# Will this change to a Trainium2 kernel pass its check?

The kernel runs 3 model parts in a row (starcoder3, gmlpb, pe) on the 8 cores of one Trainium2 chip. It is written with Tile and Bass and kept as a source tree under src/, which a build step joins into one file. The check builds it, runs it in the instruction-level simulator with the race detector on, and compares the outputs with a reference. The source before the change passes.

## The change

~~~diff
--- a/src/pe/mlp.py
+++ b/src/pe/mlp.py
@@ -8,9 +8,10 @@
         pe.wait(s.m["e", "w_up"], *(s.m["eh2", t] for t in range(TILES)))
         for k in range(8):
             last = pe.e.matmul(ps[:, :T], lhsT=s.ew["w_up"][:, k, m * 128 : (m + 1) * 128], rhs=s.eh2[:, k], start=k == 0, stop=k == 7)
+            if (m, k) in ((0, 7), (1, 3)):
+                steps = next(spread)
         blocks.append((b, ps[:, :T], pe.mark(last)))
-        if m < 2:
-            s.m["spread"] = next(spread)
+    s.m["spread"] = steps
     rstd, shift = s.espread[:, 0], s.espread[:, 1]
     dve.wait(*s.m["spread"], s.m["egw"])
     for m, (b, ps, done) in enumerate(blocks):
~~~

## Review

The diff moves the next(spread) calls of src/pe/mlp.py from after the marks of blocks m=0 and m=1 into the matmul loop at (m, k) of (0, 7) and (1, 3). The question for this file is what spread is, which banks the blocks hold, and which marks and waits stand around the loop.

~~~text
$ cat -n src/pe/mlp.py | sed -n '1,60p'
1	from src.common.fold import window
2	from src.common.kit import ALU, ACT
3	from src.pe.config import PIECES, T, TILES
4	def up(s, ring, spread):
5	    pe, act, dve, blocks = s.pe, s.act, s.dve, []
6	    for m in range(4):
7	        b, ps = ring.take(pe)
8	        pe.wait(s.m["e", "w_up"], *(s.m["eh2", t] for t in range(TILES)))
9	        for k in range(8):
10	            last = pe.e.matmul(ps[:, :T], lhsT=s.ew["w_up"][:, k, m * 128 : (m + 1) * 128], rhs=s.eh2[:, k], start=k == 0, stop=k == 7)
11	        blocks.append((b, ps[:, :T], pe.mark(last)))
12	        if m < 2:
13	            s.m["spread"] = next(spread)
14	    rstd, shift = s.espread[:, 0], s.espread[:, 1]
15	    dve.wait(*s.m["spread"], s.m["egw"])
16	    for m, (b, ps, done) in enumerate(blocks):
17	        i, tmp = s.etmp.take(dve)
18	        dve.wait(done)
19	        for c in [slice(128 * t, 128 * t + 128) for t in range(TILES)] if m == 3 else [slice(0, T)]:
20	            x = dve.mark(dve.e.tensor_tensor(tmp[:, 0, c], ps[:, c], rstd[:, c], ALU.mult))
21	            dve.wait(x)
22	            last = dve.mark(dve.e.scalar_tensor_tensor(tmp[:, 1, c], shift[:, c], s.egw[:, m, 0:1], tmp[:, 0, c], ALU.mult, ALU.add))
23	            act.wait(last)
24	            mark = act.mark(act.e.activation(s.ehid[:, m, c], tmp[:, 1, c], ACT.Gelu_apprx_tanh, bias=s.egw[:, m, 1:2], scale=1.0))
25	            s.m["ehid", c.start // 128] = mark
26	        ring.give(b, x)
27	        s.etmp.give(i, mark)
28	def scale(s):
29	    dve = s.dve
30	    dve.wait(s.m["e", "w_down"], s.m["els_m"], s.m["eb_down"])
31	    for k in range(4):
32	        s.m["e", "w_down"] = dve.mark(dve.e.tensor_tensor(s.ew["w_down"][:, k], s.ew["w_down"][:, k], s.elm, ALU.mult))
33	    s.m["ebd"] = dve.mark(dve.e.tensor_tensor(s.ebd, s.ebd, s.elm[:48], ALU.mult))
34	def residual(s):
35	    x = s.ex2s.rearrange("p R f -> p (R f)")
36	    s.dve.wait(s.m["ex2s"], s.m["ebd"])
37	    s.m["ex2b"] = s.dve.mark(s.dve.e.tensor_tensor(x, x, s.ebd, ALU.add))
38	def down(s, ring):
39	    pe, marks = s.pe, []
40	    for j, c in enumerate(PIECES):
41	        for t in range(TILES):
42	            b, ps = ring.take(pe)
43	            ps = ps[:, : c.stop - c.start]
44	            pe.wait(s.m["e", "w_down"], s.m["ehid", t])
45	            for k in range(4):
46	                last = pe.e.matmul(ps, lhsT=s.ehid[:, k, t * 128 : (t + 1) * 128], rhs=s.ew["w_down"][:, k, c], start=k == 0, stop=k == 3)
47	            done = pe.mark(last)
48	            clock = s.dve if t % 2 else s.act
49	            clock.wait(done, *s.m["block1_over"])
50	            out = s.epart[:, t, c]
51	            mark = clock.mark(clock.e.copy(out, ps) if clock is s.act else clock.e.tensor_copy(out, ps))
52	            ring.give(b, mark)
53	            marks.append(mark)
54	        s.m["egot", j] = s.exchange.scatter(f"edn{j}", s.egot[:, :, c], s.epart[:, :, c], "R (S p) i f -> S (R p) i f", marks)
55	def seed(s, ring):
56	    s.m["y2"] = []
57	    for c in PIECES:
58	        b, ps = ring.take(s.pe)
59	        s.pe.wait(s.m["ex2b"], s.m["comb"])
60	        s.pe.e.matmul(ps[:48, : c.stop - c.start], lhsT=s.c["ident"][:48, :48], rhs=s.ex2s.rearrange("p R f -> p (R f)")[:, c], start=True, stop=False)
~~~

Lines 4 to 13 show that spread is a generator argument, banks come from ring.take(pe), and mark follows the loop; with (0, 7) next(spread) now falls before pe.mark(last). Where are spread and mark defined, and where is spread used?

~~~text
$ grep -rnE 'spread|def mark|def wait|def take|def give|mlp\.up|ring = |ring\(|Ring\(' src
src/pe/mlp.py:4:def up(s, ring, spread):
src/pe/mlp.py:13:            s.m["spread"] = next(spread)
src/pe/mlp.py:14:    rstd, shift = s.espread[:, 0], s.espread[:, 1]
src/pe/mlp.py:15:    dve.wait(*s.m["spread"], s.m["egw"])
src/pe/order.py:60:    own_ring, out_ring, x_ring = B(0, 1), B(2, 3), B(4)
src/pe/order.py:76:    spread = out.statistics(s, [B(5), B(6)])
src/pe/order.py:80:    mlp.up(s, B(1, 2, 3, 4), spread)
src/pe/order.py:86:    y2_ring = B(2, 3, 4)
src/pe/plan.py:15:    s.etmp = Ring([region(s, "A", 21504 + 3072 * i).take(f"etmp{i}", [128, 2, T], F32) for i in range(2)])
src/pe/plan.py:20:    s.espread = under(f.at_ - f.first, "espread", [128, 2, T])
src/pe/plan.py:21:    s.exn = Ring([f.take(f"exn{i}", [128, 512]) for i in range(3)])
src/pe/plan.py:22:    s.epT = Ring([f.take(f"epT{i}", [128, TILES, 2, 128]) for i in range(2)])
src/pe/plan.py:28:    s.ehn = Ring([f.take(f"ehn{i}", [128, 128]) for i in range(2)])
src/pe/plan.py:42:    s.e_rope = [Ring([x.take(f"erope_{n}{i}", [128, T]) for i in range(2)]) for n, x in zip("sab", (q, q, r))]
src/pe/out.py:57:    steps = norm.spread(s, vals, s.ehilo, s.erows, s.espread, rings)
src/common/clock.py:14:    def wait(self, *marks):
src/common/clock.py:25:    def mark(self, ins):
src/common/clock.py:30:    def take(self, clock):
src/common/clock.py:40:    def give(self, i, *marks):
src/common/norm.py:37:def spread(s, vals, hilo, rows, out, rings):
src/common/warm.py:2:    ring = s.banks.ring(bank)
src/common/arena.py:24:    def take(self, name, shape, dtype=BF):
src/common/banks.py:6:    def ring(self, *ids):
src/common/banks.py:7:        return BankRing(self, ids)
src/common/banks.py:11:    def take(self, clock):
src/common/banks.py:18:    def give(self, i, *marks):
src/common/softmax.py:6:        self.e = Ring([region.take(f"{name}_e{i}", [128, width]) for i in range(3)])
src/common/softmax.py:7:        self.p = Ring([region.take(f"{name}_p{i}", [128, width]) for i in range(3)])
src/common/softmax.py:8:        self.c = Ring([region.take(f"{name}_c{i}", [128, 8], F32) for i in range(4)])
src/gmlp/order.py:6:    ring, big = s.banks.ring(1, 2), s.banks.ring(3, 4, 0)
src/gmlp/order.py:25:        gate.mix(s, b, s.banks.ring(1, 2, 3, 4))
src/gmlp/order.py:34:        gate.seed(s, b, s.banks.ring(0), x, ready)
src/gmlp/order.py:42:        ready = gate.leave(s, b, s.banks.ring(1, 2, 3), out)
src/star/first.py:8:    s.x = Ring([f.take(f"xin{i}", [128, D]) for i in range(4)])
src/star/norm2.py:13:    s.hn = Ring([t.take(f"hn{i}", [128, 384]) for i in range(2)])
src/star/order.py:72:    s.score_ring, s.flip_ring, s.mix_ring = B(2, 3, 4), B(5, 6), B(7)
src/star/order.py:131:    ring = B(2, 3, 4)
src/star/order.py:132:    s.down_ring = B(5, 6, 7)
src/star/attend.py:9:    s.pT = Ring([f.take(f"pT{i}", [128, 4, 3, 128]) for i in range(2)])
src/star/qkv.py:12:    s.rope_s = Ring([g.take(f"rope_s{i}", [128, 384]) for i in range(4)])
(41 lines in all)
~~~

The grep placed mark at src/common/clock.py:25 with wait at 14 and Ring.take at 30. Does mark number an instruction when it is called, and does it attach the increment to the instruction passed, so that a mark made late on an earlier matmul gets a wrong count?

~~~text
$ cat -n src/common/clock.py | sed -n '1,50p'
1	class Count:
2	    def __init__(self, tc, name):
3	        self.name, self.sem, self.n = name, tc.alloc_semaphore(name), 0
4	    def add(self, ins, by=1):
5	        ins.then_inc(self.sem, by)
6	        return self.expect(by)
7	    def expect(self, by):
8	        self.n += by
9	        return (self, self.n)
10	class Clock(Count):
11	    def __init__(self, tc, engine, name):
12	        super().__init__(tc, name)
13	        self.e, self.seen = engine, {}
14	    def wait(self, *marks):
15	        for mark in marks:
16	            if mark is None:
17	                continue
18	            if isinstance(mark, list):
19	                self.wait(*mark)
20	                continue
21	            count, n = mark
22	            if self.seen.get(count.name, 0) < n:
23	                self.e.wait_ge(count.sem, n)
24	                self.seen[count.name] = n
25	    def mark(self, ins):
26	        return self.add(ins)
27	class Ring:
28	    def __init__(self, slots):
29	        self.slots, self.credit, self.n = slots, [[] for _ in slots], 0
30	    def take(self, clock):
31	        i, slot, marks = self.open()
32	        clock.wait(*marks)
33	        return i, slot
34	    def open(self):
35	        i = self.n % len(self.slots)
36	        self.n += 1
37	        marks, self.credit[i] = self.credit[i], None
38	        assert marks is not None, "the slot's last readers come later in the program"
39	        return i, self.slots[i], marks
40	    def give(self, i, *marks):
41	        self.credit[i] = [*(self.credit[i] or []), *marks]
~~~

The grep placed norm.spread at src/common/norm.py:37, called from src/pe/out.py:57. Which PE instructions and marks does each step of that generator issue, where are its yields, and which banks does it take from rings?

~~~text
$ cat -n src/common/norm.py | sed -n '1,60p'
1	from src.common.kit import I32, ALU, AX, EPS
2	SEED, C0, C1 = float(0x5F1FFFF9), 1.68191391, 0.703952253
3	def root(s, v, y, ready):
4	    s.dve.wait(ready)
5	    s.pool.wait(s.dve.mark(s.dve.e.tensor_scalar(v, v, EPS, None, ALU.add)), s.m["half"])
6	    half = s.half[v.base_partition() : v.base_partition() + v.shape[0], : v.shape[1]]
7	    return s.pool.mark(s.pool.e.tensor_tensor(y, v, half, ALU.pow))
8	def rsqrt1(s, v, y, t, w):
9	    d = s.dve
10	    chain = lambda ins: d.wait(d.mark(ins))
11	    d.e.tensor_scalar(w[:, 0:1], v, -C1, -C1 * EPS, ALU.mult, ALU.add)
12	    d.e.tensor_scalar(w[:, 1:2], v, -0.5, -0.5 * EPS, ALU.mult, ALU.add)
13	    chain(d.e.tensor_scalar(v, v, EPS, None, ALU.add))
14	    chain(d.e.tensor_scalar(t.bitcast(I32), v.bitcast(I32), 1, None, ALU.logical_shift_right))
15	    chain(d.e.tensor_scalar(y.bitcast(I32), t.bitcast(I32), -1.0, SEED, ALU.mult, ALU.add))
16	    for i, c0 in enumerate((C0, 1.5)):
17	        chain(d.e.tensor_scalar(t, y, w[:, i : i + 1], y, ALU.mult, ALU.mult))
18	        chain(d.e.scalar_tensor_tensor(y, t, c0, y, ALU.add, ALU.mult))
19	def finish1(s, got, c, width, arrived):
20	    d = s.dve
21	    d.wait(arrived)
22	    chain = lambda ins: d.wait(d.mark(ins))
23	    chain(d.e.tensor_reduce(c[:, 0:2], got.rearrange("p R t -> p t R"), AX.X, ALU.add))
24	    chain(d.e.tensor_scalar(c[:, 0:2], c[:, 0:2], 1.0 / width, None, ALU.mult))
25	    chain(d.e.scalar_tensor_tensor(c[:, 2:3], c[:, 0:1], c[:, 0:1], c[:, 1:2], ALU.mult, ALU.subtract))
26	    chain(d.e.tensor_scalar(c[:, 2:3], c[:, 2:3], -1.0, 0.0, ALU.mult, ALU.max))
27	    rsqrt1(s, c[:, 2:3], c[:, 3:4], c[:, 4:5], c[:, 5:7])
28	def finish(s, got, tot, small, n, width, arrived):
29	    d = s.dve
30	    d.wait(arrived)
31	    d.wait(d.mark(d.e.tensor_reduce(tot, got.rearrange("p R i t -> p i t R"), AX.X, ALU.add)))
32	    d.wait(d.mark(d.e.tensor_scalar(tot, tot, 1.0 / width, None, ALU.mult)))
33	    var, y, t = (small[:, i, :n] for i in range(3))
34	    d.wait(d.mark(d.e.tensor_tensor(t, tot[:, :, 0], tot[:, :, 0], ALU.mult)))
35	    d.wait(d.mark(d.e.tensor_tensor(var, tot[:, :, 1], t, ALU.subtract)))
36	    d.wait(root(s, var, y, d.mark(d.e.tensor_scalar(var, var, 0.0, None, ALU.max))))
37	def spread(s, vals, hilo, rows, out, rings):
38	    dve, pe, act, tiles = s.dve, s.pe, s.act, vals.shape[1]
39	    dve.wait(dve.mark(dve.e.tensor_copy(hilo[:, :, :, 0], vals)))
40	    split = dve.mark(dve.e.tensor_tensor(hilo[:, :, :, 1], vals, hilo[:, :, :, 0], ALU.subtract))
41	    marks, n = [split, split], tiles * 128
42	    def evacuate(j, last, dst, src, b):
43	        clock = (dve, act)[j]
44	        clock.wait(pe.mark(last))
45	        marks[j] = clock.mark(clock.e.tensor_copy(dst, src) if clock is dve else clock.e.copy(dst, src))
46	        rings[j].give(b, marks[j])
47	    yield
48	    for j in range(2):
49	        b, ps = rings[j].take(pe)
50	        pe.wait(split)
51	        for t in range(tiles):
52	            last = pe.e.matmul(ps[:2, t * 128 : (t + 1) * 128], lhsT=hilo[:, t, j], rhs=s.c["ident"], start=True, stop=True)
53	        evacuate(j, last, rows[:, j], ps[:2, :n], b)
54	    yield
55	    for j in range(2):
56	        b, ps = rings[j].take(pe)
57	        pe.wait(marks[j])
58	        evacuate(j, pe.e.matmul(ps[:, :n], lhsT=s.c["ones"][:2, :], rhs=rows[:, j], start=True, stop=True), out[:, j], ps[:, :n], b)
59	    yield marks
~~~

The grep also placed out.statistics at src/pe/order.py:76 and norm.spread at src/pe/out.py:57. What does the generator run before its first yield, and what is passed as vals and rings?

~~~text
$ cat -n src/pe/out.py | sed -n '1,70p'
1	from src.common import norm
2	from src.common.banks import half
3	from src.common.kit import ALU, ACT
4	from src.pe.config import N, T, D, TILES
5	def tile(s, t, ring):
6	    pe, dve, act = s.pe, s.dve, s.act
7	    b, ps = ring.take(pe)
8	    o = ps[:, :128]
9	    pe.wait(s.m["e", "w_o"], s.m["emixall", t])
10	    for k in range(8):
11	        last = pe.e.matmul(o, lhsT=s.emixall[:, k, t * 128 : (t + 1) * 128], rhs=s.ew["w_o"][:, k], start=k == 0, stop=k == 7)
12	    done = pe.mark(last)
13	    slot, d = s.ehn.take(dve)
14	    dve.wait(done, s.m["els_a"], s.m["exown"])
15	    m = dve.mark(dve.e.tensor_tensor(d, o, s.els, ALU.mult))
16	    ring.give(b, m)
17	    dve.wait(m)
18	    x2 = dve.mark(dve.e.scalar_tensor_tensor(s.ex2[:, t], d, 1.0, s.exown[:, t], ALU.mult, ALU.add, accum_out=s.est[:, t, 0:1]))
19	    s.ehn.give(slot, x2)
20	    act.wait(x2, s.m.get(("ex2", t - 1)))
21	    s.m["ex2", t] = act.mark(act.e.activation(s.ejunk, s.ex2[:, t], ACT.Square, accum_out=s.est[:, t, 1:2]))
22	def send_stats(s):
23	    s.m["est"] = s.exchange.gather("est", s.egot_st, s.est, "R p i t -> S p R i t", [s.m["ex2", t] for t in range(TILES)])
24	def send_residual(s):
25	    s.m["ex2s"] = s.exchange.scatter("ex2", s.ex2s, s.ex2, "R (S p) i f -> S (i p) R f", [s.m["ex2", t] for t in range(TILES)])
26	def send_x2(s, t, ring):
27	    pe, g, c = s.pe, s.vec_at[N + "g_m"], slice(128 * t, 128 * t + 128)
28	    b, ps = ring.take(pe)
29	    pe.wait(s.m["ex2", t])
30	    done = pe.mark(pe.e.transpose(half(ps)[:, :128], s.ex2[:, t], s.c["ident"]))
31	    s.dve.wait(done)
32	    gain = s.vec_cols[:, g : g + 8][:, s.ds(s.pid["dve"], 1)]
33	    mark = s.dve.mark(s.dve.e.tensor_scalar(s.ehown[:, c], half(ps)[:, :128], gain, None, ALU.mult))
34	    ring.give(b, mark)
35	    s.m["eh2", t] = s.exchange.gather(f"eh{t}", s.eh2[:, :, c], s.ehown[:, c], "R p t -> S p R t", [mark])
36	def weight_sums(s, ring):
37	    pe, dve, g = s.pe, s.dve, s.vec_at[N + "g_m"]
38	    both = s.vec_cols[:, g : g + 16].rearrange("p (v k) -> p k v", v=2)
39	    ready = dve.mark(dve.e.tensor_copy(s.egb, both))
40	    b, ps = ring.take(pe)
41	    pe.wait(ready, s.m["e", "w_up"])
42	    for m in range(4):
43	        for k in range(8):
44	            last = pe.e.matmul(ps[:, 2 * m : 2 * m + 2], lhsT=s.ew["w_up"][:, k, m * 128 : (m + 1) * 128], rhs=s.egb[:, k], start=k == 0, stop=k == 7)
45	    done = pe.mark(last)
46	    dve.wait(done)
47	    dve.wait(dve.mark(dve.e.tensor_copy(s.egw, ps[:, :8].rearrange("p (m v) -> p m v", m=4))))
48	    ring.give(b, (dve, dve.n))
49	    u = s.vec_at[N + "b_up"]
50	    s.m["egw"] = dve.mark(dve.e.tensor_tensor(s.egw[:, :, 1], s.egw[:, :, 1], s.vec_cols[:, u : u + 4], ALU.add))
51	def statistics(s, rings):
52	    dve = s.dve
53	    norm.finish(s, s.egot_st, s.etot, s.esmall, TILES, D, s.m["est"])
54	    mean, rstd, vals = s.etot[:, :, 0], s.esmall[:, 1], s.evals
55	    dve.e.tensor_copy(vals[:, :, 0], rstd)
56	    dve.wait(dve.mark(dve.e.scalar_tensor_tensor(vals[:, :, 1], mean, -1.0, rstd, ALU.mult, ALU.mult)))
57	    steps = norm.spread(s, vals, s.ehilo, s.erows, s.espread, rings)
58	    next(steps)
59	    return steps
~~~

The grep placed the call of mlp.up with banks 1 to 4 at src/pe/order.py:80 and the spread generator with banks 5 and 6 at line 76. What runs between these two lines, and who else uses those banks around there?

~~~text
$ cat -n src/pe/order.py | sed -n '50,105p'
50	        if u == 1:
51	            qkv.turn_v(s, small)
52	        if u in (4, 6, 8):
53	            attend.product(s, u // 2 - 2, mr)
54	            attend.send(s, u // 2 - 2)
55	        if u > 5:
56	            fill(s, (2, 4, 2)[u - 6])
57	        if 2 <= u < 8:
58	            attend.turn(s, u - 2, tr)
59	    s.preload(ACT.Gelu_apprx_tanh)
60	    own_ring, out_ring, x_ring = B(0, 1), B(2, 3), B(4)
61	    fill(s, 5)
62	    down.settle(s)
63	    down.send(s, 4)
64	    out.weight_sums(s, B(4))
65	    enter.add_bias(s)
66	    for t in range(3):
67	        out.tile(s, t, out_ring)
68	        fill(s, 4)
69	        if t < 2:
70	            out.send_x2(s, t, x_ring)
71	    out.send_stats(s)
72	    out.send_x2(s, 2, x_ring)
73	    mlp.scale(s)
74	    own(3, own_ring, s.act)
75	    fill(s, 99)
76	    spread = out.statistics(s, [B(5), B(6)])
77	    down.settle(s)
78	    down.send_rows(s, 3, [s.m["eh2", 2]])
79	    down.send(s, 5, after=s.m["eh2", 2])
80	    mlp.up(s, B(1, 2, 3, 4), spread)
81	    out.send_residual(s)
82	    mlp.residual(s)
83	    own(4, own_ring, s.act)
84	    down.send_rows(s, 4)
85	    mlp.down(s, B(4, 5, 6, 7))
86	    y2_ring = B(2, 3, 4)
87	    mlp.seed(s, y2_ring)
88	    own(5, own_ring)
89	    down.send_rows(s, 5)
90	    for j, clock in enumerate((s.act, s.dve, s.act)):
91	        warm.keep(s, 2, 6)
92	        mlp.own(s, j, y2_ring, clock)
~~~

Clock.mark takes the next count when called and puts the increment on the instruction passed (clock.py:4-9, 25-26). At (0, 7) norm.spread marks both rows before the m=0 block's mark, so the two copies' waits may be met early; hazards: early reads of banks 5 and 6, and PE counts. In lib, how does then_inc treat an instruction behind the newest, and which detector rules exist?

~~~text
$ grep -rnE 'def then_inc|[Rr]ace detect|class .*Race|data race|semaphore race|race_detector|detect_race|uninit' lib/concourse
(library or docs, not printed)
~~~

The grep's printed lines named no then_inc definition, so its treatment of an earlier instruction stays open; it pointed to the race classes in lib/concourse/race_detector.pyi at lines 41 to 54 and RaceDetector at 112. What separates a data race, a semaphore race and a bank conflict there?

~~~text
$ cat -n lib/concourse/race_detector.pyi | sed -n '1,80p'
(library or docs, not printed)
~~~

Lines 41 to 50 list a plain race, a semaphore race and a bank conflict: two engines, readers too, in the same 32-partition quadrant of a PSUM bank without an order between them, or two matmuls of different row tiles that write the bank. The treatment of an increment put on an instruction behind the newest is still open. Where in lib/concourse and how is then_inc stated, and does any place refuse or move such an increment?

~~~text
$ grep -rnE 'then_inc\(self|then_inc.*(last|latest|later|already|previous|before|order)|(already|last|latest|later|previous).*then_inc|def then_' lib/concourse
(library or docs, not printed)
~~~

The grep pointed to then_inc in lib/concourse/bass_core_rust.pyi at line 123 and named no rule that refuses or moves an increment. Does the class around line 123 attach the increment to its own instruction, whichever instructions came after?

~~~text
$ cat -n lib/concourse/bass_core_rust.pyi | sed -n '85,140p'
(library or docs, not printed)
~~~

Lines 112 to 126 make then_inc a method of each instruction's own wrapper, with no rule shown that moves it, so the m=0 increment likely rides on its own matmul. B(5) and B(6) stand at order.py:76; the first grep named banks.py. How does a bank ring map banks to tensors, and which marks does PE await when it takes one?

~~~text
$ cat -n src/common/banks.py | sed -n '1,40p'
1	from src.common.kit import BF
2	class Banks:
3	    def __init__(self, arena):
4	        self.ap = [b[:, :] for b in arena.banks]
5	        self.credit = [[] for _ in self.ap]
6	    def ring(self, *ids):
7	        return BankRing(self, ids)
8	class BankRing:
9	    def __init__(self, banks, ids):
10	        self.banks, self.ids, self.n = banks, ids, 0
11	    def take(self, clock):
12	        i = self.ids[self.n % len(self.ids)]
13	        self.n += 1
14	        marks, self.banks.credit[i] = self.banks.credit[i], None
15	        assert marks is not None, "the bank's last reader comes later in the program"
16	        clock.wait(*marks)
17	        return i, self.banks.ap[i]
18	    def give(self, i, *marks):
19	        self.banks.credit[i] = [*(self.banks.credit[i] or []), *marks]
20	def half(bank):
21	    return bank.bitcast(BF)
~~~

Each bank is one tensor and PE awaits the stored credits (banks.py:4, 14-16), so a take orders PE behind earlier readers but not a new reader behind PE. Open is whether banks 5 and 6 already hold written data, which would bear on a bad read. Which rings before line 50 of src/pe/order.py use them?

~~~text
$ cat -n src/pe/order.py | sed -n '1,50p'
1	from src.common import consts, warm
2	from src.common.kit import ACT
3	from src.pe import attend, enter, mlp, out, plan, qkv
4	from src.star import down
5	from src.star.order import fill
6	def run(s):
7	    B = s.banks.ring
8	    own = lambda j, ring, clock=s.dve: down.own(s, j, range(5), ring, clock)
9	    consts.build_late(s)
10	    s.preload(ACT.Exp)
11	    qkv.tables(s, B(1, 2))
12	    own(1, s.down_ring)
13	    fill(s, 18)
14	    enter.own_columns(s, s.pid["pool"])
15	    down.settle(s)
16	    down.send(s, 2, after=s.m["all1", 0])
17	    down.load(s, 4, [s.m["all1", 0]])
18	    plan.load(s, ("w_o", "w_up"), ())
19	    plan.store_y1(s)
20	    down.load(s, 5)
21	    plan.load(s, ("w_down",), ())
22	    plan.load_scale(s, s.els, "ls_a", None)
23	    plan.load_scale(s, s.elm, "ls_m", None)
24	    plan.load_scale(s, s.ebd, "b_down", None)
25	    enter.normalise(s, [B(i) for i in (1, 2, 3, 4)])
26	    down.send_rows(s, 0)
27	    down.send_rows(s, 1)
28	    fill(s, 2)
29	    down.settle(s)
30	    down.send(s, 3)
31	    big, small = B(1, 2), B(3, 4)
32	    sr, tr, mr = B(0, 2), B(3, 4), B(1)
33	    k, q = qkv.block(s, "w_k", big), qkv.block(s, "w_q", big)
34	    qkv.evacuate(s, "w_k", k, big, small)
35	    v = qkv.block(s, "w_v", big)
36	    qkv.evacuate(s, "w_q", q, big, small)
37	    qkv.evacuate(s, "w_v", v, big, small)
38	    fill(s, 4)
39	    for u in range(9):
40	        if u < 6:
41	            attend.scores(s, u, sr)
42	            attend.start(s, u, sr)
43	            if u:
44	                fill(s, 3)
45	            else:
46	                own(2, B(1), s.act)
47	                down.send_rows(s, 2)
48	        if 1 <= u < 7:
49	            attend.finish(s, u - 1)
50	        if u == 1:
~~~

Lines 7 to 50 show B rings there of banks 0 to 4; banks 5 to 7 serve s.down_ring (star/order.py:132), used at line 12. What bank 5 holds when DVE copies early stays open, so a bad read is not excluded. Does the check report the unordered bank access?

## Verdict

1. The change moves the two spread steps into the matmul loop at (0, 7) and (1, 3).
2. Before, pe.mark(last) for block m=0 came before next(spread), so count order equalled PE program order.
3. Clock.mark adds 1 to the count when called and puts the increment on the instruction passed (clock.py:4-9, 25-26). With n the PE count beforehand, row j=0 now expects n+1, row j=1 n+2 (norm.py:44, 53) and block m=0 n+3 (mlp.py:11).
4. PE program order is block m=0's k=7 matmul, row j=0, row j=1. Each carries one increment, so n+1 arrives with the block's matmul and n+2 with row j=0's last matmul. then_inc is likely tied to its own instruction (bass_core_rust.pyi:112-126).
5. So DVE's copy of bank 5 can run before or during row j=0's matmuls, and ACT's copy of bank 6 before row j=1's. PE's wait on split (norm.py:50) and the credits at ring take (banks.py:14-16) order PE behind DVE's split and the banks' earlier readers, not the copies behind these matmuls.
6. Block m=0's n+3 is met late, which is safe; no deadlock, since three increments serve three counts.
7. At (1, 3) the step marks its own matmuls before k=4 to 7 are issued, and the block's mark goes on k=7: counts agree. Blocks use banks 1 to 4, spread 5 and 6 (order.py:76, 80), so no bank is shared.
8. The weightiest risk is the unordered PSUM read and write: a data race. A bad read of stale bank content stays open, weighed less likely.

Forecast: data race.

## The check

~~~text
tile_stack_starcoder3_gmlpb_pe.py: 40 modules, 1908 lines
E   concourse.bass_interp.WorkerRaceCondition: Worker process crashed during simulation: 2 (exit code 1), 3 (exit code 1), 4 (exit code 1), 5 (exit code 1), 6 (exit code 1), 7 (exit code 1)
E   Worker 2 raised bass_rust.PsumBankConflict: PSUM bank conflict (core 1): DVE READ(bank5) and the earlier Activation READ(bank5) both use PSUM bank 5, partitions 0-31, and nothing orders them: the earlier instruction is Activation instruction #193 and engine DVE is only synchronized with Activation instructions through #191. Two engines may not access one 2048-byte PSUM bank within the same 32-partition quadrant at the same time, reads included and whether or not their bytes overlap (here partitions 0-127 on Activation and 0-1 on DVE): the bank is one single-ported RAM per partition and the hardware does not arbitrate. On trn2 the NEFF runs to completion and NRT reports TRAINIUM_NC_ERROR_TYPE_PSUM_COLLISION (NRT_EXEC_COMPLETED_WITH_ERR, code 1004), a colliding read can return corrupted data and a colliding Activation or DVE write is mostly dropped; measured for every pairing of a PE write, an Activation read or write and a DVE read or write in one block, clean across quadrants and across banks. Order the two with a semaphore wait, or put them on different banks. (neuron-cc's sched
E   Prior Instruction I-21435 : ACT TensorCopy wait:S[pe]>=218 out=[dt.bfloat16@timed_kernel/part5_206_set+1024:[[2560, 128], [1, 512]]] in=[dt.float32@bank5_set:[[512, 128], [1, 512]]]  update:S[act]++1 layer=timed_kernel
E   Current Instruction I-24253 : DVE TensorCopy wait:S[pe]>=221 out=[dt.bfloat16@timed_kernel/erows_254_set:[[768, 2], [1, 384]]] in=[dt.float32@bank5_set:[[512, 2], [1, 384]]]  update:S[dve]++1 layer=timed_kernel
E   Prior READ AP: PhysicalAccessPattern(ap=[[512, 128], [1, 512]], offset=0, dtype=dt.float32, dynamic_ap_info=None, memref='bank5', memsetref='bank5_set', shape_register=None, bass_ap=None)
E   Current READ AP: PhysicalAccessPattern(ap=[[512, 2], [1, 384]], offset=0, dtype=dt.float32, dynamic_ap_info=None, memref='bank5', memsetref='bank5_set', shape_register=None, bass_ap=None)
E   Prior Instruction Traceback:
E     File "test_sim_stack_starcoder3_gmlpb_pe.py", line 1161, in test_tile_stack_starcoder3_gmlpb_pe
E       _rtest()
E     File "test_sim_stack_starcoder3_gmlpb_pe.py", line 867, in test_tile_stack_starcoder3_gmlpb_pe
E       _ret = tile_stack_starcoder3_gmlpb_pe_kernel(tc, ins, outs)
E     File "src/main.py:16, in tile_stack_starcoder3_gmlpb_pe_kernel
E       schedule__run(tc, {k: whole(v) for k, v in ins.items()}, [whole(o) for o in outs])
E     File "src/schedule.py:25, in schedule__run
E       pe_order__run(s)
E     File "src/pe/order.py:75, in pe_order__run
E       star_order__fill(s, 99)
E     File "src/star/order.py:196, in star_order__fill
E       next(s.bulk, None)
E     File "src/star/order.py:191, in star_order___bulk
E       star_down__settle(s)
E     File "src/star/down.py:48, in star_down__settle
E       empty()
E     File "src/star/down.py:40, in empty
E       mark = clock.mark(clock.e.copy(out, ps) if clock is s.act else clock.e.tensor_copy(out, ps))
E   Current Instruction Traceback:
E     File "test_sim_stack_starcoder3_gmlpb_pe.py", line 1161, in test_tile_stack_starcoder3_gmlpb_pe
E       _rtest()
E     File "test_sim_stack_starcoder3_gmlpb_pe.py", line 867, in test_tile_stack_starcoder3_gmlpb_pe
E       _ret = tile_stack_starcoder3_gmlpb_pe_kernel(tc, ins, outs)
E     File "src/main.py:16, in tile_stack_starcoder3_gmlpb_pe_kernel
E       schedule__run(tc, {k: whole(v) for k, v in ins.items()}, [whole(o) for o in outs])
E     File "src/schedule.py:25, in schedule__run
E       pe_order__run(s)
E     File "src/pe/order.py:80, in pe_order__run
E       pe_mlp__up(s, B(1, 2, 3, 4), spread)
E     File "src/pe/mlp.py:12, in pe_mlp__up
E       steps = next(spread)
E     File "src/common/norm.py:53, in common_norm__spread
E       evacuate(j, last, rows[:, j], ps[:2, :n], b)
E     File "src/common/norm.py:45, in evacuate
E       marks[j] = clock.mark(clock.e.tensor_copy(dst, src) if clock is dve else clock.e.copy(dst, src))
E   (The other workers' errors are in this exception's `raised`, and on stderr.)
1 failed
~~~

## Finding the cause

The check reported it as PsumBankConflict: DVE's row copy, waiting for S[pe] of 221 (norm.py:45), is unordered with an Activation copy of bank 5 at star/down.py:40. Which lines of the changed src/pe/mlp.py place the mark after next(spread), and what can move ahead of it?

~~~text
$ cat -n src/pe/mlp.py | sed -n '1,20p'
1	from src.common.fold import window
2	from src.common.kit import ALU, ACT
3	from src.pe.config import PIECES, T, TILES
4	def up(s, ring, spread):
5	    pe, act, dve, blocks = s.pe, s.act, s.dve, []
6	    for m in range(4):
7	        b, ps = ring.take(pe)
8	        pe.wait(s.m["e", "w_up"], *(s.m["eh2", t] for t in range(TILES)))
9	        for k in range(8):
10	            last = pe.e.matmul(ps[:, :T], lhsT=s.ew["w_up"][:, k, m * 128 : (m + 1) * 128], rhs=s.eh2[:, k], start=k == 0, stop=k == 7)
11	            if (m, k) in ((0, 7), (1, 3)):
12	                steps = next(spread)
13	        blocks.append((b, ps[:, :T], pe.mark(last)))
14	    s.m["spread"] = steps
15	    rstd, shift = s.espread[:, 0], s.espread[:, 1]
16	    dve.wait(*s.m["spread"], s.m["egw"])
17	    for m, (b, ps, done) in enumerate(blocks):
18	        i, tmp = s.etmp.take(dve)
19	        dve.wait(done)
20	        for c in [slice(128 * t, 128 * t + 128) for t in range(TILES)] if m == 3 else [slice(0, T)]:
~~~

Line 13 puts m=0's mark after next(spread) at line 12, and a mark at k == 7 before line 11 would restore the order. The traceback names star/down.py:40 as the earlier reader of bank 5. Does that file give the bank back with ACT's mark, so that PE's take of the bank waits for that copy?

~~~text
$ cat -n src/star/down.py | sed -n '18,55p'
18	def load_bias(s):
19	    s.m["bd"] = s.stream.load(s.bd, s.ins[N + "b_down"].partition_broadcast(128))
20	def add_bias(s, t):
21	    s.dve.wait(s.m["bd"], s.m["x2", t], s.m["hn", t][2])
22	    s.m["x2b", t] = s.dve.mark(s.dve.e.tensor_tensor(s.x2[:, t], s.x2[:, t], s.bd, ALU.add))
23	def send_residual(s):
24	    s.m["x2s"] = s.exchange.scatter("x2", s.x2s, s.x2, "R (S p) i f -> S (i p) R f", [*(s.m["x2b", t] for t in range(TILES)), s.m["h2", 4]])
25	    s.m["residual_sent"] = s.exchange.read
26	def partial(s, j, t, ring, clock):
27	    pe = s.pe
28	    c = next(i for i, (f, n) in enumerate(CHUNKS) if f <= t < f + n)
29	    b, ps = ring.take(pe)
30	    pe.wait(s.m["hid", c], s.m["wd", j])
31	    for k in range(6):
32	        if k:
33	            yield
34	        last = pe.e.matmul(ps, lhsT=s.hid[:, k, t * 128 : (t + 1) * 128], rhs=s.wd[j][:, k], start=k == 0, stop=k == 5)
35	    done = pe.mark(last)
36	    def empty():
37	        over = (s.m["attention_over"], s.m["part_sent", j - SLOTS] if j > SLOTS else None)
38	        clock.wait(done, *over)
39	        out = s.part[j][:, t]
40	        mark = clock.mark(clock.e.copy(out, ps) if clock is s.act else clock.e.tensor_copy(out, ps))
41	        ring.give(b, mark)
42	        s.m["partial", j, t] = mark
43	    s.unsettled = empty
44	    yield
45	def settle(s):
46	    empty, s.unsettled = s.unsettled, None
47	    if empty:
48	        empty()
49	def send(s, j, t0=0, n=TILES, after=None):
50	    marks = [s.m["partial", j, t] for t in range(t0, t0 + n)]
51	    if (j, t0) == (0, 0):
52	        marks.append(s.exchange.signal("free", [s.m["residual_sent"], *s.m["h_read"]]))
53	    tiles = slice(t0, t0 + n)
54	    mark = s.exchange.scatter(f"dn{j}_{t0}", s.got[j][:, tiles], s.part[j][:, tiles], "R (S p) i f -> S (R p) i f", [*marks, after])
55	    s.m.setdefault(("got", j), []).append(mark)
~~~

Yes: star/down.py:40-41 gives the bank back with the copy's mark, so PE's take of bank 5 waits for ACT, while DVE's order reaches ACT only through the row matmuls' mark. Does marking block m's last matmul at k == 7, ahead of the spread step, make the check pass?

The check names DVE's copy of bank 5 to erows (norm.py:45), waiting for S[pe] of 221, unordered with ACT's earlier copy of bank 5 (star/down.py:40). PE's ring take waits for that ACT copy before the row matmuls, so DVE is ordered behind ACT only through those matmuls' increment. The moved next(spread) (mlp.py:11-12, pair (0, 7)) runs before line 13 marks block m=0. Row j=0 therefore expects 221, row j=1 222 and the block 223 (three marks in call order, one each), but the increment rides on its instruction and PE issues the block's k=7 matmul first. That matmul raises S[pe] to 221, so DVE can read bank 5 before the row j=0 matmuls have waited for ACT or written.

~~~diff
--- a/src/pe/mlp.py
+++ b/src/pe/mlp.py
@@ -8,9 +8,10 @@
         pe.wait(s.m["e", "w_up"], *(s.m["eh2", t] for t in range(TILES)))
         for k in range(8):
             last = pe.e.matmul(ps[:, :T], lhsT=s.ew["w_up"][:, k, m * 128 : (m + 1) * 128], rhs=s.eh2[:, k], start=k == 0, stop=k == 7)
+            if k == 7:
+                blocks.append((b, ps[:, :T], pe.mark(last)))
             if (m, k) in ((0, 7), (1, 3)):
                 steps = next(spread)
-        blocks.append((b, ps[:, :T], pe.mark(last)))
     s.m["spread"] = steps
     rstd, shift = s.espread[:, 0], s.espread[:, 1]
     dve.wait(*s.m["spread"], s.m["egw"])
~~~

The check likely passes: block m=0 takes 221 and the rows 222 and 223, in PE's program order, so DVE and ACT read banks 5 and 6 after the row matmuls. The second step stays after k=3 of block m=1, where marks already agreed with program order.

~~~text
tile_stack_starcoder3_gmlpb_pe.py: 40 modules, 1909 lines
Relative error of output 0 in the simulator: 5.431e-03
Relative error of output 1 in the simulator: 8.131e-03
Relative error of output 2 in the simulator: 9.059e-03
1 passed
~~~

The fix was run again with one part left out at a time (lines of the changed kernel):
- src/pe/mlp.py:11: needed; without it: E   AssertionError: the bank's last reader comes later in the program
- src/pe/mlp.py:13: needed; without it: E   AssertionError: I-24246: 2 semaphore updates (pe, pe) on one instruction; bass accepts 1. The compiler would reject pe. Put pe on a later instruction.

## Why

In src/pe/mlp.py the change ran next(spread) at (0, 7) before block m=0's pe.mark(last). Clock.mark counts when called, while the increment rides on the instruction passed. Row j=0's mark therefore stood for 221, yet the block's k=7 matmul, earlier in PE's order, could already bring S[pe] there. DVE's copy of bank 5 to erows thus lost its order behind ACT's copy (star/down.py:40), whose mark PE awaits on taking the bank; the check reported this pair. Marking at k == 7, before the spread step, passed.

Step 8 of the verdict slipped: it weighed an unordered PSUM read and write as a data race, but the check raised PsumBankConflict over two reads of bank 5, by ACT and DVE.

In mlp.up, marks called in PE's instruction order held, and a block mark called after marks on later matmuls failed.

Read before the verdict: src/pe/mlp.py:1-60, src/common/clock.py:1-50, src/common/norm.py:1-60, src/pe/out.py:1-70, src/pe/order.py:50-105, lib/concourse/race_detector.pyi:1-80, lib/concourse/bass_core_rust.pyi:85-140, src/common/banks.py:1-40, src/pe/order.py:1-50.
